# Will this change to a Trainium2 kernel pass its check?

The kernel runs 3 model parts in a row (internvit, dcn, santa) on the 8 cores of one Trainium2 chip. It is written with Tile and Bass and kept as a source tree under src/, which a build step joins into one file. The check builds it, runs it in the instruction-level simulator with the race detector on, and compares the outputs with a reference. The source before the change passes.

## The change

~~~diff
--- a/src/common/env.py
+++ b/src/common/env.py
@@ -1,6 +1,7 @@
 from src.common.consts import Consts
 from src.common.exchange import Exchange
 from src.common.order import Order
+from src.common.pipeline import Pipeline
 from src.common.rank import Rank
 from src.common.stream import Stream
 from src.common.tables import Tables
@@ -12,6 +13,7 @@
         self.rank = Rank(tc.nc)
         self.exchange = Exchange(tc)
         self.order = Order(tc)
+        self.pipeline = Pipeline(self)
         self.stream = Stream(self)
         self.tables = Tables(tc.nc)
         self.consts = Consts(tc.nc, arena)
--- a/src/common/evac.py
+++ b/src/common/evac.py
@@ -1,10 +1,7 @@
 from src.common.kinds import ACT, ALU
 from src.common.tables import GELU
 def copy(nc, engine, out, ps):
-    if engine == "act":
-        nc.scalar.copy(out, ps)
-    else:
-        nc.vector.tensor_copy(out, ps)
+    return nc.scalar.copy(out, ps) if engine == "act" else nc.vector.tensor_copy(out, ps)
 def biased(nc, engine, out, ps, bias):
     if engine == "act":
         nc.scalar.activation(out, ps, ACT.Identity, bias=bias)
@@ -22,5 +19,5 @@
         nc.vector.tensor_scalar(out, ps, bias, 0.0, ALU.add, ALU.max)
 def gelu(env, out, ps, bias):
     env.tables.use(GELU)
-    env.nc.scalar.activation(out, ps, ACT.Gelu_apprx_tanh, bias=bias)
+    return env.nc.scalar.activation(out, ps, ACT.Gelu_apprx_tanh, bias=bias)
 
--- /dev/null
+++ b/src/common/pipeline.py
@@ -0,0 +1,32 @@
+class Group:
+    def __init__(self, shape, parts, engine, evacuate, out):
+        self.shape, self.parts, self.engine, self.evacuate, self.out = shape, parts, engine, evacuate, out
+class Pipeline:
+    def __init__(self, env):
+        self.env = env
+        self.made = env.tc.alloc_semaphore("groups_made")
+        self.empty = {e: env.tc.alloc_semaphore(f"groups_emptied_{e}") for e in ("act", "dve")}
+    def run(self, name, groups, banks, reads):
+        nc, made, empty, done = self.env.nc, self.made, self.empty, {}
+        engines = {"act": nc.scalar, "dve": nc.vector}
+        counts, last = {"act": 0, "dve": 0}, []
+        tiles = [self.env.banks.take(b, groups[0].shape) for b in banks[: len(groups)]]
+        with self.env.tc.tile_critical(name=name, done=done):
+            for i, g in enumerate(groups):
+                ps = tiles[i % len(tiles)]
+                if i >= len(tiles):
+                    nc.tensor.wait_ge(*last[i - len(tiles)])
+                for n, (view, pairs) in enumerate(g.parts):
+                    for j, (lhsT, rhs) in enumerate(pairs):
+                        mm = nc.tensor.matmul(ps[view], lhsT, rhs, start=j == 0, stop=j == len(pairs) - 1)
+                mm.then_inc(made, 1)
+                engines[g.engine].wait_ge(made, i + 1)
+                counts[g.engine] += 1
+                g.evacuate(ps[:]).then_inc(empty[g.engine], 1)
+                last.append((empty[g.engine], counts[g.engine]))
+                done.setdefault(last[-1], []).append(g.out)
+            done.setdefault((made, len(groups)), []).extend(reads)
+            for e, n in counts.items():
+                if n:
+                    done[empty[e], n] += [t[:] for t in tiles]
+
--- a/src/common/transpose.py
+++ b/src/common/transpose.py
@@ -1,4 +1,4 @@
 def turn(env, out, in_):
     n = in_.shape[0]
-    env.nc.tensor.transpose(out, in_, env.consts.identity[:n, :n])
+    return env.nc.tensor.transpose(out, in_, env.consts.identity[:n, :n])
 
--- a/src/dcn/output.py
+++ b/src/dcn/output.py
@@ -6,7 +6,8 @@
     for g in (0, 1):
         ps = ring.next([OWN, 8, 128], BF16)
         for c in range(8):
-            turn(env, ps[:, c, :], env.sb["dcn_y1"][:, 8 * g + c, :])
+            last = turn(env, ps[:, c, :], env.sb["dcn_y1"][:, 8 * g + c, :])
         out.append(ps)
+    env.order.mark("dcn_y1", last)
     return out
 
--- a/src/internvit/mlp.py
+++ b/src/internvit/mlp.py
@@ -1,20 +1,26 @@
 from src.common import evac
-from src.common.matmul import accumulate
+from src.common.pipeline import Group
 from src.internvit.config import CHUNKS
-def up(env, half, ring, parts=range(4)):
+ALL = slice(None)
+def weights(env, name):
+    return [env.sb[f"{name}_{i}"][:] for i in range(4)]
+def up(env, half, banks, parts=range(4)):
     nc, sb = env.nc, env.sb
-    h2 = sb[f"iv_h2all{half}"]
+    h2, groups = sb[f"iv_h2all{half}"], []
     for m in parts:
-        ps = ring.next([128, 512])
-        first = accumulate(nc, ps[:], [(env.stream.chunk("iv_wup", c)[:, m * 128 : (m + 1) * 128], h2[:, :, c, :]) for c in range(CHUNKS)])
-        if m == 0:
-            env.order.mark(f"up{half}", first)
-        evac.gelu(env, sb[f"iv_hid{half}"][:, m, :], ps[:], sb["iv_bup"][:, m : m + 1])
-def down(env, half, ring, parts=range(CHUNKS)):
+        pairs = [(env.stream.chunk("iv_wup", c)[:, m * 128 : (m + 1) * 128], h2[:, :, c, :]) for c in range(CHUNKS)]
+        out, bias = sb[f"iv_hid{half}_{m}"][:], sb["iv_bup"][:, m : m + 1]
+        groups.append(Group([128, 512], [(ALL, pairs)], "act", lambda ps, out=out, bias=bias: evac.gelu(env, out, ps, bias), out))
+    env.pipeline.run(f"iv_up{half}_{parts[0]}", groups, banks, weights(env, "iv_wup") + [h2[:]])
+def down(env, half, banks):
     nc, sb = env.nc, env.sb
-    hid, part = sb[f"iv_hid{half}"], sb[f"iv_part{half}"]
-    for n in parts:
-        ps = ring.next([128, 8, 64])
-        accumulate(nc, ps[:], [(env.stream.chunk("iv_wdown", k)[:, n * 128 : (n + 1) * 128], hid[:, k, :]) for k in range(4)])
-        evac.copy(nc, "act" if n % 2 else "dve", part[:, :, n, :], ps[:])
+    part, groups = sb[f"iv_part{half}"], []
+    hid = [sb[f"iv_hid{half}_{k}"][:] for k in range(4)]
+    for n in range(CHUNKS):
+        pairs = [(env.stream.chunk("iv_wdown", k)[:, n * 128 : (n + 1) * 128], hid[k]) for k in range(4)]
+        engine, out = "act" if n % 2 else "dve", part[:, :, n, :]
+        def empty(ps, engine=engine, out=out):
+            return evac.copy(nc, engine, out, ps.rearrange("p (s t) -> p s t", t=64))
+        groups.append(Group([128, 512], [(ALL, pairs)], engine, empty, part[:]))
+    env.pipeline.run(f"iv_down{half}", groups, banks, weights(env, "iv_wdown") + hid)
 
--- a/src/internvit/plan.py
+++ b/src/internvit/plan.py
@@ -46,7 +46,8 @@
     out += halves("iv_inv_m", [128, 2, 64], F32, proj, normed)
     out += halves("iv_h2", [128, 8, 64], BF16, proj, down)
     out += halves("iv_h2all", [128, 8, 8, 64], BF16, ("load", "iv_proj1"), up)
-    out += halves("iv_hid", [128, 4, 512], BF16, up, down)
+    for m in range(4):
+        out += [Buf(f"iv_hid{b}_{m}", [128, 512], BF16, up[b], down[b]) for b in (0, 1)]
     out += halves("iv_part", [128, 8, 8, 64], BF16, down, ("dcn_first", "sa_norm"))
     out += halves("iv_recv", [128, 8, 512], BF16, ("iv_proj1", "dcn_deep2"), finish)
     out += halves("iv_yT", [128, 8, 64], BF16, finish, ("sa_norm", "sa_norm"))
--- a/src/santa/mlp.py
+++ b/src/santa/mlp.py
@@ -1,21 +1,27 @@
 from src.common import evac
-from src.common.matmul import accumulate
+from src.common.pipeline import Group
 from src.santa.config import CHUNKS, OWN
-def up(env, ring, parts):
+ALL = slice(None)
+def up(env, banks, parts):
     nc, sb = env.nc, env.sb
+    groups, hall = [], sb["sa_hall"]
     for m in parts:
-        ps = ring.next([128, 8, OWN])
-        first = accumulate(nc, ps[:], [(env.stream.chunk("sa_wup", c)[:, m * 128 : (m + 1) * 128], sb["sa_hall"][:, :, c, :]) for c in range(CHUNKS)])
-        if m == 0:
-            env.order.mark("sa_up", first)
-        evac.gelu(env, sb["sa_hid"][:, m, :].rearrange("p (r t) -> p r t", t=OWN), ps[:], env.vectors.col("santa_b_up", m))
-def down(env, ring):
+        pairs = [(env.stream.chunk("sa_wup", c)[:, m * 128 : (m + 1) * 128], hall[:, :, c, :]) for c in range(CHUNKS)]
+        out, bias = sb[f"sa_hid_{m}"][:], env.vectors.col("santa_b_up", m)
+        groups.append(Group([128, 8 * OWN], [(ALL, pairs)], "act", lambda ps, out=out, bias=bias: evac.gelu(env, out, ps, bias), out))
+    env.pipeline.run(f"sa_up_{parts[0]}", groups, banks, [sb[f"sa_wup_{c}"][:] for c in range(CHUNKS)] + [hall[:]])
+def down(env, banks):
     nc, sb = env.nc, env.sb
+    groups, part = [], sb["sa_part"]
+    hid = [sb[f"sa_hid_{k}"][:] for k in range(8)]
     for n in range(0, CHUNKS, 2):
-        ps = ring.next([128, 2, 8, OWN])
+        parts = []
         for u in (0, 1):
             cols = slice((n + u) * 128, (n + u + 1) * 128)
-            accumulate(nc, ps[:, u], [(env.stream.chunk("sa_wdown", k)[:, cols], sb["sa_hid"][:, k, :]) for k in range(8)])
-        out = sb["sa_part"][:, :, n : n + 2, :].rearrange("p s u t -> p u s t")
-        evac.copy(nc, "act" if n % 4 else "dve", out, ps[:])
+            parts.append(((ALL, u), [(env.stream.chunk("sa_wdown", k)[:, cols], hid[k]) for k in range(8)]))
+        engine, out = "act" if n % 4 else "dve", part[:, :, n : n + 2, :].rearrange("p s u t -> p u s t")
+        def empty(ps, engine=engine, out=out):
+            return evac.copy(nc, engine, out, ps.rearrange("p u (s t) -> p u s t", t=OWN))
+        groups.append(Group([128, 2, 8 * OWN], parts, engine, empty, part[:]))
+    env.pipeline.run("sa_down", groups, banks, [sb[f"sa_wdown_{k}"][:] for k in range(8)] + hid)
 
--- a/src/santa/plan.py
+++ b/src/santa/plan.py
@@ -1,13 +1,12 @@
 from src.common.arena import Buf
 from src.common.kinds import BF16, F32
 def buffers():
-    return [
+    return [Buf(f"sa_hid_{m}", [128, 192], BF16, "sa_up", "sa_down") for m in range(8)] + [
         Buf("sa_c", [128, 16, 24], BF16, "sa_norm", "sa_norm"),
         Buf("sa_sq", [128, 16, 24], BF16, "sa_norm", "sa_norm"),
         Buf("sa_inv", [128, 2, 24], F32, "sa_norm", "sa_norm"),
         Buf("sa_h", [128, 16, 24], BF16, "sa_norm", "sa_finish"),
         Buf("sa_hall", [128, 8, 16, 24], BF16, "dcn_deep2", "sa_up"),
-        Buf("sa_hid", [128, 8, 192], BF16, "sa_up", "sa_down"),
         Buf("sa_part", [128, 8, 16, 24], BF16, "sa_down", "sa_finish"),
         Buf("sa_recv", [128, 8, 384], BF16, "sa_norm", "sa_finish"),
         Buf("sa_yT", [128, 16, 24], BF16, "sa_finish", "sa_finish"),
--- a/src/schedule.py
+++ b/src/schedule.py
@@ -74,11 +74,11 @@
     iv_weights.own_rows(env)
     env.stream.enter("iv_norm", depth=8)
 def first_perceptron(env):
-    ring, small = env.banks.ring(0, 1, 2, 3, 4, 5), env.banks.ring(6, 7)
+    ring, small = (0, 1, 2, 3, 4, 5), env.banks.ring(6, 7)
     second = front.Project(env, 1, small)
     second.project()
     mlp.up(env, 0, ring, (0,))
-    env.stream.enter("iv_attend0", "iv_proj0", "iv_proj1", "iv_up0", depth=4, behind="up0")
+    env.stream.enter("iv_attend0", "iv_proj0", "iv_proj1", "iv_up0", depth=4, behind="proj1")
     second.center()
     mlp.up(env, 0, ring, (1,))
     second.send()
@@ -86,7 +86,7 @@
     mlp.down(env, 0, ring)
     send_part(env, 0)
 def second_perceptron(env):
-    ring, small = env.banks.ring(0, 1, 2, 3, 4, 5), env.banks.ring(6, 7)
+    ring, small = (0, 1, 2, 3, 4, 5), env.banks.ring(6, 7)
     mlp.up(env, 1, ring)
     finish.total(env, 0, small)
     env.exchange.gather(env.sb["dcn_xT"][:], env.sb["iv_yT0"][:], "R p c t -> S p R c t")
@@ -126,14 +126,14 @@
     slots = [LANDING[name].slot(env.sb, rank) for rank in range(CORES)]
     env.exchange.send_to_zero(slots, env.sb[name][:], env.sb[rows][:])
 def santa(env, turned):
-    ring, small = env.banks.ring(0, 1, 2, 5), env.banks.ring(6, 7)
+    ring, small = (0, 1, 2, 5), env.banks.ring(6, 7)
     sb = env.sb
     warm.keep(env, 5, 10, sb["sa_wup_0"][:, 0, 0:512])
     sa_mlp.up(env, ring, range(1))
-    env.stream.enter("dcn_deep3", "dcn_join", "sa_norm", "sa_up", "sa_down", depth=4, behind="sa_up")
+    env.stream.enter("dcn_deep3", "dcn_join", "sa_norm", "sa_up", "sa_down", depth=4, behind="dcn_y1")
     send_rows(env, turned)
     sa_mlp.up(env, ring, range(1, 8))
-    sa_mlp.down(env, env.banks.ring(0, 1, 2, 3, 4, 5))
+    sa_mlp.down(env, (0, 1, 2, 3, 4, 5))
     env.exchange.scatter(sb["sa_recv"][:], sb["sa_part"][:].rearrange("p s n t -> p s (n t)"))
     store(env, [(LANDING["y0_0"], env.outs[0], CUTS[0]), (LANDING["y0_1"], env.outs[0], CUTS[1])])
     warm.keep(env, 6, 14, sb["sa_wup_0"][:, 0, 0:512])
~~~

## Review

The diff replaces ring-based accumulation in the two perceptrons with a Pipeline class that uses manual semaphores inside a tile_critical block, and moves two stream holds from up0 and sa_up to proj1 and dcn_y1. The first question is how src/schedule.py orders the stages.

~~~text
$ cat -n src/schedule.py | sed -n '1,80p'
1	from contextlib import ExitStack
2	from src.common import consts, vectors, warm
3	from src.common.arena import Arena
4	from src.common.banks import Banks
5	from src.common.env import Env
6	from src.common.kinds import ENG, PSUM
7	from src.common.tables import LN_EXP
8	from src.common.outputs import Landing, store
9	from src.common.rank import CORES
10	from src.common.tokens import CUTS
11	from src.dcn import config as dcn_config
12	from src.dcn import first as dcn_first
13	from src.dcn import output as dcn_output
14	from src.dcn import plan as dcn_plan
15	from src.dcn import rest as dcn_rest
16	from src.dcn import weights as dcn_weights
17	from src.internvit import config as iv_config
18	from src.internvit import finish, front, mlp, qkv
19	from src.internvit import plan as iv_plan
20	from src.internvit import weights as iv_weights
21	from src.santa import config as sa_config
22	from src.santa import finish as sa_finish
23	from src.santa import mlp as sa_mlp
24	from src.santa import norm as sa_norm
25	from src.santa import plan as sa_plan
26	from src.santa import weights as sa_weights
27	STAGES = ["load", "iv_norm", "iv_attend0", "iv_proj0", "iv_proj1", "iv_up0", "iv_down0"]
28	STAGES += ["iv_up1", "iv_finish0", "iv_down1", "dcn_first", "dcn_deep2", "dcn_cross1", "dcn_deep3", "dcn_join"]
29	STAGES += ["sa_norm", "sa_up", "sa_down", "sa_finish"]
30	LANDING = {n: Landing(n, rows, width) for n, rows, width in (("y0_0", 64, 1024), ("y0_1", 64, 1024), ("y1", 64, 2048), ("y2", 24, 2048))}
31	def run(tc, ins, outs):
32	    with ExitStack() as stack:
33	        pool = stack.enter_context(tc.tile_pool(name="arena", bufs=1))
34	        psum = stack.enter_context(tc.tile_pool(name="banks", bufs=1, space=PSUM))
35	        weights = iv_weights.weights(ins) + dcn_weights.weights(ins) + sa_weights.weights(ins)
36	        bufs = consts.buffers(STAGES[0], STAGES[-1]) + vectors.buffers(STAGES[0], STAGES[-1])
37	        bufs += iv_plan.buffers() + dcn_plan.buffers() + sa_plan.buffers()
38	        bufs += [landing.buffer("sa_norm", "sa_finish") for landing in LANDING.values()]
39	        bufs += [b for w in weights for b in w.buffers()]
40	        env = Env(tc, ins, outs, Arena(pool, STAGES, bufs), Banks(psum))
41	        env.stream.add(iv_weights.first_loads(ins), weights)
42	        sb = env.sb
43	        stack.enter_context(tc.manual_schedule(engines={ENG.PE, ENG.Activation, ENG.DVE, ENG.Pool}))
44	        setup(env)
45	        with env.exchange.open([sb["iv_mixr0"][:], sb["iv_mixr1"][:], sb["iv_h2all0"][:]], 3, "first"):
46	            units = front.keys_and_values(env)
47	            folds = [lambda: dcn_first.fold(env, "dcn_wd1"), lambda: dcn_first.fold(env, "dcn_wc0"), lambda: dcn_first.bias_plus_one(env)]
48	            front.attention(env, units, folds)
49	        with env.exchange.open([sb["iv_h2all1"][:], sb["iv_recv0"][:]], 2, "second"):
50	            first_perceptron(env)
51	        with env.exchange.open([sb[n][:] for n in ("dcn_xT", "dcn_hid1r", "dcn_x1r")], 3, "third"):
52	            second_perceptron(env)
53	            dcn_columns(env)
54	        with env.exchange.open([sb["sa_hall"][:], sb["iv_recv1"][:]], 2, "fourth"):
55	            send_part(env, 1)
56	            columns, deep = dcn_tokens(env)
57	            sa_norm.apply(env, env.banks.ring(6, 7))
58	            env.exchange.gather(sb["sa_hall"][:], sb["sa_h"][:], "R p c t -> S p R c t")
59	        with env.exchange.open([sb["sa_recv"][:]] + [sb[n][:] for n in LANDING], 5, "fifth"):
60	            santa(env, rows_of_y0_and_y1(env, columns, deep))
61	def setup(env):
62	    env.tables.use(LN_EXP)
63	    env.stream.enter("load", depth=8)
64	    iv_weights.early_columns(env)
65	    qkv.prepare(env)
66	    for page, prefix, names in (
67	        (0, "internvit", iv_config.VECTORS),
68	        (0, "dcn", dcn_config.VECTORS),
69	        (1, "dcn", dcn_config.MORE_VECTORS),
70	        (1, "santa", sa_config.VECTORS),
71	    ):
72	        for v in names:
73	            env.vectors.load(page, f"{prefix}_{v}", env.ins[f"{prefix}_{v}"][:], env.nc.gpsimd)
74	    iv_weights.own_rows(env)
75	    env.stream.enter("iv_norm", depth=8)
76	def first_perceptron(env):
77	    ring, small = env.banks.ring(0, 1, 2, 3, 4, 5), env.banks.ring(6, 7)
78	    second = front.Project(env, 1, small)
79	    second.project()
80	    mlp.up(env, 0, ring, (0,))
~~~

Lines 27-60 show the stage list, a manual schedule over PE, Activation, DVE and Pool, and five exchange windows; Env is built before manual_schedule. The question now is what follows in first_perceptron, second_perceptron, dcn_tokens and santa, and what precedes each Pipeline run.

~~~text
$ cat -n src/schedule.py | sed -n '76,150p'
76	def first_perceptron(env):
77	    ring, small = env.banks.ring(0, 1, 2, 3, 4, 5), env.banks.ring(6, 7)
78	    second = front.Project(env, 1, small)
79	    second.project()
80	    mlp.up(env, 0, ring, (0,))
81	    env.stream.enter("iv_attend0", "iv_proj0", "iv_proj1", "iv_up0", depth=4, behind="up0")
82	    second.center()
83	    mlp.up(env, 0, ring, (1,))
84	    second.send()
85	    mlp.up(env, 0, ring, (2, 3))
86	    mlp.down(env, 0, ring)
87	    send_part(env, 0)
88	def second_perceptron(env):
89	    ring, small = env.banks.ring(0, 1, 2, 3, 4, 5), env.banks.ring(6, 7)
90	    mlp.up(env, 1, ring)
91	    finish.total(env, 0, small)
92	    env.exchange.gather(env.sb["dcn_xT"][:], env.sb["iv_yT0"][:], "R p c t -> S p R c t")
93	    mlp.down(env, 1, ring)
94	def send_part(env, half):
95	    env.exchange.scatter(env.sb[f"iv_recv{half}"][:], env.sb[f"iv_part{half}"][:].rearrange("p s n t -> p s (n t)"))
96	def dcn_columns(env):
97	    ring = env.banks.ring(0, 1, 2, 3, 4, 5)
98	    sb = env.sb
99	    dcn_first.own_columns(env)
100	    dcn_first.deep(env, ring)
101	    env.exchange.scatter(sb["dcn_hid1r"][:], sb["dcn_hid1"][:])
102	    dcn_first.cross(env, ring)
103	    env.exchange.scatter(sb["dcn_x1r"][:], sb["dcn_x1"][:])
104	def dcn_tokens(env):
105	    ring, small = env.banks.ring(0, 1, 2, 3, 4, 5), env.banks.ring(6, 7)
106	    dcn_rest.deep2(env, ring)
107	    env.stream.enter("iv_down0", "iv_up1", "iv_finish0", "iv_down1", "dcn_first", "dcn_deep2", depth=4, behind="dcn_wd2")
108	    columns = dcn_rest.cross1(env, ring, small)
109	    env.stream.enter("dcn_cross1", depth=4, behind="dcn_wc1")
110	    deep = dcn_rest.deep3(env, ring)
111	    dcn_rest.join(env, columns, deep, sa_config.MINE)
112	    return columns, deep
113	def rows_of_y0_and_y1(env, columns, deep):
114	    turned = [finish.turn_rows(env, 0, env.banks.ring(6))]
115	    finish.total(env, 1, env.banks.ring(7))
116	    for others in sa_config.OTHERS:
117	        dcn_rest.join(env, columns, deep, others)
118	    turned.append(finish.turn_rows(env, 1, env.banks.ring(7)))
119	    return turned + dcn_output.turn_rows(env, env.banks.ring(3, 4))
120	def send_rows(env, turned):
121	    for name, rows, banks in (("y0_0", "iv_rows0", turned[:1]), ("y0_1", "iv_rows1", turned[1:2]), ("y1", "dcn_rows", turned[2:])):
122	        for g, ps in enumerate(banks):
123	            env.nc.scalar.copy(env.sb[rows][:, g * 1024 : (g + 1) * 1024], ps[:].rearrange("p c d -> p (c d)"))
124	        send(env, name, rows)
125	def send(env, name, rows):
126	    slots = [LANDING[name].slot(env.sb, rank) for rank in range(CORES)]
127	    env.exchange.send_to_zero(slots, env.sb[name][:], env.sb[rows][:])
128	def santa(env, turned):
129	    ring, small = env.banks.ring(0, 1, 2, 5), env.banks.ring(6, 7)
130	    sb = env.sb
131	    warm.keep(env, 5, 10, sb["sa_wup_0"][:, 0, 0:512])
132	    sa_mlp.up(env, ring, range(1))
133	    env.stream.enter("dcn_deep3", "dcn_join", "sa_norm", "sa_up", "sa_down", depth=4, behind="sa_up")
134	    send_rows(env, turned)
135	    sa_mlp.up(env, ring, range(1, 8))
136	    sa_mlp.down(env, env.banks.ring(0, 1, 2, 3, 4, 5))
137	    env.exchange.scatter(sb["sa_recv"][:], sb["sa_part"][:].rearrange("p s n t -> p s (n t)"))
138	    store(env, [(LANDING["y0_0"], env.outs[0], CUTS[0]), (LANDING["y0_1"], env.outs[0], CUTS[1])])
139	    warm.keep(env, 6, 14, sb["sa_wup_0"][:, 0, 0:512])
140	    sa_finish.total(env, env.banks.ring(7))
141	    store(env, [(LANDING["y1"], env.outs[1], CUTS[0])], "sa_total")
142	    sa_finish.rows(env, small)
143	    send(env, "y2", "sa_rows")
144	    store(env, [(LANDING["y2"], env.outs[2], [(0, 24, 0)])])
~~~

This asks where the orders, marks and waits of Order, the stream's behind argument and every tile_critical or semaphore occur over the whole of src/.

~~~text
$ grep -rnE 'order\.|behind|tile_critical|alloc_semaphore|then_inc|wait_ge|sem_' src
src/internvit/proj.py:24:            env.order.mark(f"proj{half}", first)
src/internvit/mlp.py:11:            env.order.mark(f"up{half}", first)
src/internvit/front.py:62:        25: [first.project, lambda: env.stream.enter("iv_attend0", depth=8, behind="proj0")],
src/schedule.py:81:    env.stream.enter("iv_attend0", "iv_proj0", "iv_proj1", "iv_up0", depth=4, behind="up0")
src/schedule.py:107:    env.stream.enter("iv_down0", "iv_up1", "iv_finish0", "iv_down1", "dcn_first", "dcn_deep2", depth=4, behind="dcn_wd2")
src/schedule.py:109:    env.stream.enter("dcn_cross1", depth=4, behind="dcn_wc1")
src/schedule.py:133:    env.stream.enter("dcn_deep3", "dcn_join", "sa_norm", "sa_up", "sa_down", depth=4, behind="sa_up")
src/dcn/first.py:19:        env.order.mark(weight, first)
src/dcn/rest.py:12:        env.order.mark(weight, first)
src/common/outputs.py:16:    def store(self, env, out, cuts, behind):
src/common/outputs.py:22:                if behind:
src/common/outputs.py:23:                    env.order.hold(dma.ins, behind)
src/common/outputs.py:24:def store(env, jobs, behind=None):
src/common/outputs.py:27:            landing.store(env, out, cuts, behind)
src/common/stream.py:20:        self.sems = [env.tc.alloc_semaphore(f"stream{i}") for i in range(RING)]
src/common/stream.py:29:    def enter(self, *stages, depth=1, behind=None):
src/common/stream.py:34:            self.issue(now, depth, behind, f"stream_{stages[-1]}")
src/common/stream.py:35:    def issue(self, loads, depth, behind, name):
src/common/stream.py:37:        with self.env.tc.tile_critical(name=name, done=done) as section:
src/common/stream.py:38:            if behind:
src/common/stream.py:39:                self.env.order.hold(section, behind)
src/common/stream.py:42:                    nc.sync.wait_ge(*flying[-depth])
src/common/stream.py:46:                nc.sync.dma_start(out=out, in_=src).then_inc(sem, 16)
src/common/order.py:9:        self.tc.add_manual_dep(inst, self.marks[name].name, SYNC, reason=f"held behind {name}")
src/common/exchange.py:13:            sent = len(self.sources) * self.tc.nc.gpsimd.remote_dma_broadcast_local_sem_inc
src/santa/mlp.py:10:            env.order.mark("sa_up", first)
src/santa/finish.py:13:            env.order.mark("sa_total", part)
src/build.py:187:        order.append(name)
~~~

The grep shows marks in proj.py, mlp.py, first.py, rest.py and finish.py, and holds in order.py, stream.py and outputs.py. The question now is what Stream.enter and issue wait on.

~~~text
$ cat -n src/common/stream.py | sed -n '1,75p'
1	from collections import Counter
2	from src.common.arena import Buf
3	from src.common.kinds import BF16
4	RING = 8
5	class Weight:
6	    def __init__(self, name, w, need, last, per=1, early="load"):
7	        self.name, self.w, self.per = name, w, per
8	        self.k, self.n = w.shape
9	        self.early, self.need, self.last = early, need, last
10	    def buffers(self):
11	        shape = [128, self.per, self.n]
12	        return [Buf(f"{self.name}_{i}", shape, BF16, None, self.last, self.need, self.early) for i in range(self.k // 128 // self.per)]
13	    def loads(self):
14	        rows = 128 * self.per
15	        for i in range(self.k // rows):
16	            yield f"{self.name}_{i}", self.w[i * rows : (i + 1) * rows, :].rearrange("(c p) n -> p c n", p=128)
17	class Stream:
18	    def __init__(self, env):
19	        self.env = env
20	        self.sems = [env.tc.alloc_semaphore(f"stream{i}") for i in range(RING)]
21	        self.turn = 0
22	        self.waiting, self.per = [], {}
23	    def add(self, first, weights):
24	        self.per = {w.name: w.per for w in weights}
25	        self.waiting = first + [load for w in weights for load in w.loads()]
26	    def chunk(self, name, c):
27	        per = self.per[name]
28	        return self.env.sb[f"{name}_{c // per}"][:, c % per, :]
29	    def enter(self, *stages, depth=1, behind=None):
30	        born = self.env.sb.plan.born
31	        now = [(self.env.sb[name][:], src) for name, src in self.waiting if born[name] in stages]
32	        self.waiting = [(name, src) for name, src in self.waiting if born[name] not in stages]
33	        if now:
34	            self.issue(now, depth, behind, f"stream_{stages[-1]}")
35	    def issue(self, loads, depth, behind, name):
36	        nc, counts, flying, done = self.env.nc, Counter(), [], {}
37	        with self.env.tc.tile_critical(name=name, done=done) as section:
38	            if behind:
39	                self.env.order.hold(section, behind)
40	            for out, src in loads:
41	                if len(flying) >= depth:
42	                    nc.sync.wait_ge(*flying[-depth])
43	                sem = self.sems[self.turn % RING]
44	                self.turn += 1
45	                counts[sem.num] += 16
46	                nc.sync.dma_start(out=out, in_=src).then_inc(sem, 16)
47	                flying.append((sem, counts[sem.num]))
48	                done[flying[-1]] = [out]
~~~

The new code takes banks by Banks.take and reads PSUM tiles through Pipeline. The question is how take and next allocate a bank.

~~~text
$ cat -n src/common/banks.py | sed -n '1,40p'
1	from src.common.kinds import F32, size_of
2	BANK_BYTES = 2048
3	class Banks:
4	    def __init__(self, pool):
5	        self.pool = pool
6	        self.count = 0
7	    def take(self, bank, shape, dtype=F32):
8	        n = size_of(dtype)
9	        for d in shape[1:]:
10	            n *= d
11	        self.count += 1
12	        tag = f"bank{bank}x{-(-n // BANK_BYTES)}"
13	        return self.pool.tile(list(shape), dtype, name=f"{tag}_{self.count}", tag=tag, offset=bank * BANK_BYTES)
14	    def ring(self, *ids):
15	        return Ring(self, ids)
16	class Ring:
17	    def __init__(self, banks, ids):
18	        self.banks, self.ids, self.turn = banks, ids, 0
19	    def next(self, shape, dtype=F32):
20	        bank = self.ids[self.turn % len(self.ids)]
21	        self.turn += 1
22	        return self.banks.take(bank, shape, dtype)
~~~

The buffer plan names stages for each Buf, such as iv_hid from up to down. The question is how Arena places buffers and whether its tiles share memory with others.

~~~text
$ cat -n src/common/arena.py | sed -n '1,80p'
1	import random
2	from src.common.kinds import size_of
3	ALIGN = 64
4	SMALL = 2048
5	PROLOGUE = 2
6	LIMIT = 207 * 1024
7	class Buf:
8	    def __init__(self, name, shape, dtype, first, last, need=None, early=None):
9	        self.name, self.shape, self.dtype, self.first, self.last = name, list(shape), dtype, first, last
10	        self.need, self.early = need, early
11	    def bytes(self):
12	        n = size_of(self.dtype)
13	        for d in self.shape[1:]:
14	            n *= d
15	        return -(-n // ALIGN) * ALIGN
16	class Plan:
17	    def __init__(self, bufs, stages, seed):
18	        self.at = {s: i for i, s in enumerate(stages)}
19	        self.stages = stages
20	        self.placed, self.offset, self.born = [], {}, {}
21	        fixed = [b for b in bufs if b.first is not None]
22	        random.Random(seed).shuffle(fixed)
23	        fixed.sort(key=lambda b: (self.at[b.last] < PROLOGUE, -b.bytes()))
24	        fits = all(self.put(b, self.at[b.first]) for b in fixed)
25	        born, self.lateness = 0, 0 if fits else float("inf")
26	        for b in bufs if fits else ():
27	            if b.first is None:
28	                tries = range(max(born, self.at[b.early]), self.at[b.need] + 1)
29	                born = next((s for s in tries if self.put(b, s)), len(stages))
30	                self.lateness += born * b.bytes() if born < len(stages) else float("inf")
31	    def put(self, b, born):
32	        last, n = self.at[b.last], b.bytes()
33	        assert born <= last, b.name
34	        busy = sorted((o, o + m) for o, m, lo, hi in self.placed if lo <= last and born <= hi)
35	        gaps, end = [], 0
36	        for o, e in busy + [(LIMIT, LIMIT)]:
37	            if o - end >= n:
38	                gaps.append((end, o))
39	            end = max(end, e)
40	        if not gaps:
41	            return False
42	        spot = gaps[-1][1] - n if n < SMALL and b.first is not None else gaps[0][0]
43	        self.placed.append((spot, n, born, last))
44	        self.offset[b.name], self.born[b.name] = spot, self.stages[born]
45	        return True
46	def best_plan(bufs, stages, tries=200):
47	    plan = min((Plan(bufs, stages, seed) for seed in range(tries)), key=lambda p: p.lateness)
48	    assert plan.lateness < float("inf"), "arena: no plan fits"
49	    return plan
50	class Arena:
51	    def __init__(self, pool, stages, bufs):
52	        self.pool = pool
53	        self.bufs = {b.name: b for b in bufs}
54	        assert len(self.bufs) == len(bufs), "two buffers of one name"
55	        self.plan = best_plan(bufs, stages)
56	        self.tiles = {}
57	    def __getitem__(self, name):
58	        if name not in self.tiles:
59	            b = self.bufs[name]
60	            self.tiles[name] = self.pool.tile(b.shape, b.dtype, name=name, tag=name, offset=self.plan.offset[name])
61	        return self.tiles[name]
~~~

The stream issues its loads in a tile_critical with counts from zero each time, the banks are pool tiles at fixed offsets, and arena tiles are placed by stage lifetimes. The Pipeline passes a done dictionary to tile_critical, keyed by a semaphore and a count, and the docs folder may explain it in prose. This asks which docs pages describe tile_critical bodies.

~~~text
$ grep -rnE 'tile_critical|done=' docs
(library or docs, not printed)
~~~

The docs grep points to docs/trainium-docs/programming-models/02-tile.md lines 118-160. Which waits does a section with done= make, per tile and per engine, at its entry and after its end?

~~~text
$ cat -n docs/trainium-docs/programming-models/02-tile.md | sed -n '114,170p'
(library or docs, not printed)
~~~

Lines 118-170 of 02-tile.md say that the body gets no waits between its own instructions, that the body's use of a tile is over once every value it is listed under is reached, and that a left-out tensor written by the context brings the drains back with a warning. Biases iv_bup and santa_b_up are read in the new body and are not listed. This asks which lines of src/ read or write them, or iv_hid, sa_hid, iv_part, sa_part, sa_hall or iv_h2all.

~~~text
$ grep -rnE 'iv_hid|sa_hid|iv_part|sa_part|sa_hall|iv_h2all|dcn_y1|iv_bup|santa_b_up' src
src/internvit/mlp.py:6:    h2 = sb[f"iv_h2all{half}"]
src/internvit/mlp.py:12:        evac.gelu(env, sb[f"iv_hid{half}"][:, m, :], ps[:], sb["iv_bup"][:, m : m + 1])
src/internvit/mlp.py:15:    hid, part = sb[f"iv_hid{half}"], sb[f"iv_part{half}"]
src/internvit/front.py:15:        self.env.exchange.gather(sb[f"iv_h2all{half}"][:], sb[f"iv_h2{half}"][:], "R p c t -> S p R c t")
src/internvit/plan.py:24:        Buf("iv_bup", [128, 4], F32, "iv_norm", "iv_up1"),
src/internvit/plan.py:48:    out += halves("iv_h2all", [128, 8, 8, 64], BF16, ("load", "iv_proj1"), up)
src/internvit/plan.py:49:    out += halves("iv_hid", [128, 4, 512], BF16, up, down)
src/internvit/plan.py:50:    out += halves("iv_part", [128, 8, 8, 64], BF16, down, ("dcn_first", "sa_norm"))
src/internvit/fold.py:9:    nc.vector.tensor_add(sb["iv_bup"][:], ps[:], vec.cols("internvit_b_up"))
src/schedule.py:45:        with env.exchange.open([sb["iv_mixr0"][:], sb["iv_mixr1"][:], sb["iv_h2all0"][:]], 3, "first"):
src/schedule.py:49:        with env.exchange.open([sb["iv_h2all1"][:], sb["iv_recv0"][:]], 2, "second"):
src/schedule.py:54:        with env.exchange.open([sb["sa_hall"][:], sb["iv_recv1"][:]], 2, "fourth"):
src/schedule.py:58:            env.exchange.gather(sb["sa_hall"][:], sb["sa_h"][:], "R p c t -> S p R c t")
src/schedule.py:95:    env.exchange.scatter(env.sb[f"iv_recv{half}"][:], env.sb[f"iv_part{half}"][:].rearrange("p s n t -> p s (n t)"))
src/schedule.py:137:    env.exchange.scatter(sb["sa_recv"][:], sb["sa_part"][:].rearrange("p s n t -> p s (n t)"))
src/dcn/output.py:9:            turn(env, ps[:, c, :], env.sb["dcn_y1"][:, 8 * g + c, :])
src/dcn/plan.py:18:        Buf("dcn_y1", [128, 16, 64], BF16, "dcn_join", "sa_finish"),
src/dcn/rest.py:51:        nc.vector.tensor_add(sb["dcn_y1"][:, half, tokens], deep[g][:, :, tokens], t[:, half, :])
src/santa/norm.py:4:    return env.sb["dcn_y1"][:, :, MINE]
src/santa/config.py:7:SHARDED = {"santa_w_up": 1, "santa_b_up": 0, "santa_w_down": 0}
src/santa/mlp.py:8:        first = accumulate(nc, ps[:], [(env.stream.chunk("sa_wup", c)[:, m * 128 : (m + 1) * 128], sb["sa_hall"][:, :, c, :]) for c in range(CHUNKS)])
src/santa/mlp.py:11:        evac.gelu(env, sb["sa_hid"][:, m, :].rearrange("p (r t) -> p r t", t=OWN), ps[:], env.vectors.col("santa_b_up", m))
src/santa/mlp.py:18:            accumulate(nc, ps[:, u], [(env.stream.chunk("sa_wdown", k)[:, cols], sb["sa_hid"][:, k, :]) for k in range(8)])
src/santa/mlp.py:19:        out = sb["sa_part"][:, :, n : n + 2, :].rearrange("p s u t -> p u s t")
src/santa/plan.py:9:        Buf("sa_hall", [128, 8, 16, 24], BF16, "dcn_deep2", "sa_up"),
src/santa/plan.py:10:        Buf("sa_hid", [128, 8, 192], BF16, "sa_up", "sa_down"),
src/santa/plan.py:11:        Buf("sa_part", [128, 8, 16, 24], BF16, "sa_down", "sa_finish"),
~~~

The grep shows iv_bup written in fold.py line 9 and the vectors page read in santa/mlp.py. The new streams are held behind proj1 and dcn_y1. Which instruction does proj.py mark under proj1?

~~~text
$ cat -n src/internvit/proj.py | sed -n '1,60p'
1	from src.common.kinds import BF16, repeat
2	from src.common.matmul import accumulate
3	from src.common.norms import ColumnNorm
4	from src.common.tokens import OWN
5	from src.common.transpose import turn
6	from src.internvit.config import CHUNKS, EPS
7	def scaled_biases(env):
8	    nc, sb, vec = env.nc, env.sb, env.vectors
9	    nc.vector.tensor_mul(sb["iv_lsb_a"][:], vec.cols("internvit_ls_a"), vec.cols("internvit_b_o"))
10	    nc.vector.tensor_mul(sb["iv_lsb_m"][:], vec.cols("internvit_ls_m"), vec.cols("internvit_b_down"))
11	def residual(env, half, ring):
12	    nc, sb = env.nc, env.sb
13	    ps = ring.next([128, CHUNKS, OWN], BF16)
14	    for c in range(CHUNKS):
15	        turn(env, ps[:, c, :], sb["iv_own"][:, half, c * 128 : (c + 1) * 128])
16	    nc.vector.tensor_add(sb[f"iv_xb{half}"][:], ps[:], repeat(sb["iv_lsb_a"][:], 2, OWN))
17	    nc.vector.tensor_add(sb[f"iv_xbb{half}"][:], sb[f"iv_xb{half}"][:], repeat(sb["iv_lsb_m"][:], 2, OWN))
18	def project(env, half, ring):
19	    nc, sb, vec = env.nc, env.sb, env.vectors
20	    ps = ring.next([128, CHUNKS, OWN])
21	    for m in range(CHUNKS):
22	        first = accumulate(nc, ps[:, m, :], [(env.stream.chunk("iv_wo", r)[:, m * 128 : (m + 1) * 128], sb[f"iv_mixr{half}"][:, r, :]) for r in range(8)])
23	        if m == 0:
24	            env.order.mark(f"proj{half}", first)
25	    tmp = sb[f"iv_tmp{half}"]
26	    nc.vector.tensor_mul(tmp[:], ps[:], vec.spread("internvit_ls_a", OWN))
27	    nc.vector.tensor_add(sb[f"iv_x1{half}"][:], tmp[:], sb[f"iv_xb{half}"][:])
28	def keep(env, half):
29	    sb = env.sb
30	    env.nc.vector.tensor_add(sb[f"iv_x1b{half}"][:], sb[f"iv_tmp{half}"][:], sb[f"iv_xbb{half}"][:])
31	class Norm:
32	    def __init__(self, env, half, ring):
33	        x1, c, sq, inv, self.h2 = (env.sb[f"iv_{n}{half}"][:] for n in ("x1", "c", "sq", "inv_m", "h2"))
34	        self.columns = ColumnNorm(env, x1, ring.next([128, 2, OWN]), inv, c, sq, EPS)
35	    def center(self):
36	        self.columns.mean()
37	        self.columns.squares()
38	    def scale(self):
39	        self.columns.variance()
40	        self.columns.scale(self.h2)
~~~

The bias of the Santa perceptron comes from env.vectors.col. Does col return a slice of a tile, and which engines write that tile?

~~~text
$ cat -n src/common/vectors.py | sed -n '1,60p'
1	from src.common.arena import Buf
2	from src.common.kinds import BF16, F32, P, repeat
3	PAGES = 2
4	def buffers(first, last):
5	    out = []
6	    for i in range(PAGES):
7	        out += [Buf(f"vec_rows{i}", [P, P], BF16, first, last), Buf(f"vec_cols{i}", [P, P], F32, first, last)]
8	    return out
9	class Vectors:
10	    def __init__(self, env):
11	        self.env, self.at, self.used = env, {}, [0] * PAGES
12	        for i in range(PAGES):
13	            env.nc.vector.memset(env.sb[f"vec_rows{i}"][:], 0.0)
14	    def load(self, page, name, ap, queue):
15	        n, start = ap.shape[0] // P, self.used[page]
16	        rows = self.env.sb[f"vec_rows{page}"][start : start + n, :]
17	        queue.dma_start(out=rows, in_=ap.rearrange("(c p) -> c p", p=P))
18	        self.at[name] = (page, start, n)
19	        self.used[page] += n
20	        assert self.used[page] <= P
21	    def turn(self, page, ring):
22	        env = self.env
23	        ps = ring.next([P, P], BF16)
24	        env.nc.tensor.transpose(ps[:], env.sb[f"vec_rows{page}"][:], env.consts.identity[:])
25	        env.nc.vector.tensor_copy(env.sb[f"vec_cols{page}"][:], ps[:])
26	    def cols(self, name):
27	        page, start, n = self.at[name]
28	        return self.env.sb[f"vec_cols{page}"][:, start : start + n]
29	    def col(self, name, c=0):
30	        return self.cols(name)[:, c : c + 1]
31	    def spread(self, name, width):
32	        return repeat(self.cols(name), 2, width)
33	    def bias_pair(self, name, c, width):
34	        page, start, _ = self.at[name]
35	        one = self.env.consts.identity[:, start + c : start + c + 1]
36	        return self.env.sb[f"vec_rows{page}"][:], one.broadcast_to([P, width])
~~~

Both biases are left out of done. The second stream is now held behind dcn_y1, marked in turn_rows. The question is how deep keeps its banks up to the join calls in src/dcn/rest.py.

~~~text
$ cat -n src/dcn/rest.py | sed -n '1,60p'
1	from src.common.kinds import ACT
2	from src.common.matmul import accumulate
3	from src.common.norms import ColumnNorm
4	from src.common.tokens import OWN
5	from src.dcn.config import EPS
6	def chunk(env, out, weight, x, biases, m):
7	    cols = slice(m * 128, (m + 1) * 128)
8	    pairs = [(env.stream.chunk(weight, c)[:, cols], part) for c, part in enumerate(x)]
9	    pairs += [env.vectors.bias_pair(b, m, OWN) for b in biases]
10	    first = accumulate(env.nc, out, pairs)
11	    if m == 0:
12	        env.order.mark(weight, first)
13	def deep2(env, ring):
14	    x = [env.sb["dcn_hid1r"][:, r, 64 * j : 64 * j + 64] for r in range(8) for j in (0, 1)]
15	    ps = ring.next([128, 8, OWN])
16	    for m in range(8):
17	        chunk(env, ps[:, m, :], "dcn_wd2", x, ["dcn_b_d2"], m)
18	    env.nc.scalar.activation(env.sb["dcn_hid2"][:], ps[:], ACT.Relu)
19	def cross1(env, ring, small):
20	    nc, sb = env.nc, env.sb
21	    x = [sb["dcn_x1r"][:, r, 64 * j : 64 * j + 64] for r in range(8) for j in (0, 1)]
22	    for g in (0, 1):
23	        ps = ring.next([128, 8, OWN])
24	        for m in range(8):
25	            chunk(env, ps[:, m, :], "dcn_wc1", x, ["dcn_b_c1"], 8 * g + m)
26	        x2 = sb["dcn_x2"][:, 8 * g : 8 * g + 8, :]
27	        nc.vector.tensor_mul(x2, ps[:], sb["iv_yT0"][:])
28	        nc.vector.tensor_add(x2, x2, sb["dcn_x1r"][:, 4 * g : 4 * g + 4].rearrange("p r (j t) -> p (r j) t", t=OWN))
29	    x2, inv, c, sq = (sb[f"dcn_{n}"][:] for n in ("x2", "inv", "c", "sq"))
30	    columns = ColumnNorm(env, x2, small.next([128, 2, OWN]), inv, c, sq, EPS)
31	    columns.mean()
32	    columns.squares()
33	    columns.variance()
34	    columns.gain(env.vectors.spread("dcn_g_n", OWN))
35	    return columns
36	def deep3(env, ring):
37	    x = [env.sb["dcn_hid2"][:, c, :] for c in range(8)]
38	    out = []
39	    for g in (0, 1):
40	        ps = ring.next([128, 8, OWN])
41	        for m in range(8):
42	            chunk(env, ps[:, m, :], "dcn_wd3", x, ["dcn_b_d3", "dcn_b_n"], 8 * g + m)
43	        out.append(ps)
44	    return out
45	def join(env, columns, deep, tokens):
46	    nc, sb = env.nc, env.sb
47	    t = sb["dcn_t"][:, :, tokens]
48	    columns.scale(t, tokens)
49	    for g in (0, 1):
50	        half = slice(8 * g, 8 * g + 8)
51	        nc.vector.tensor_add(sb["dcn_y1"][:, half, tokens], deep[g][:, :, tokens], t[:, half, :])
~~~

The lines read showed vec_cols and iv_bup written by DVE, and banks 3 and 4 for deep released after the joins. 02-tile.md line 160 is the rule on left-out tensors. Still open are the exact reach of that drain for iv_bup and vec_cols, and the placement that Plan chooses with the split hid buffers. Does the changed kernel pass the check?

## Verdict

1. The change puts four perceptron phases into tile_critical sections with done=, splits both hid buffers, and holds two streams behind proj1 and dcn_y1.
2. Before, Tile ordered each matmul and evacuation. Now made orders PE before the evacuation, and empty orders a bank's reuse; in iv down, group 6 waits for group 0's DVE count. Each key's semaphore is raised by one engine, and 02-tile.md line 157 adds the entry count.
3. Hid is listed at its gelu's count; weights, h2all or sa_hall, and hid as input at the last made count; banks and part at the evacuation counts. Line 153 of 02-tile.md orders later users on them.
4. Banks: deep and the turned DCN rows use 3 and 4 (deep3 is the fourth and fifth ring turn). Santa up takes 0, 1, 2, 5; down takes 0, 1, 2, 3, 4 and 5, with 3 and 4 after send_rows is traced.
5. Holds: proj.py line 24 marks proj1 before line 81 of schedule.py; turn_rows marks dcn_y1 before santa. Both loads may start earlier, but Tile still waits for earlier users of their bytes.
6. iv_bup and vec_cols are read but unlisted. Line 160 likely keeps drains.
7. Open, and weighing most: Plan may place weights differently, since 1024 and 384 byte buffers go to the top gap. A weight born too late for its first read could give a bad read or stop the build (arena.py line 48); lives and sums are unchanged, so this is unlikely.

Forecast: passes.

## The check

~~~text
tile_stack_internvit_dcn_santa.py: 46 modules, 1288 lines
Relative error of output 0 in the simulator: 3.241e-03
Relative error of output 1 in the simulator: 5.237e-03
Relative error of output 2 in the simulator: 5.907e-03
1 passed
~~~

## What the pass rests on

The run passed with relative errors up to 5.907e-03; the printed output does not show what became of the drain and placement questions. The wait that guards bank reuse in pipeline.py is the candidate. Where do the docs describe the race detector and its RaceCondition?

~~~text
$ grep -rnE 'RaceCondition|race detector|vector clock' docs
(library or docs, not printed)
~~~

What are the lines of Pipeline.run around the wait on last?

~~~text
$ cat -n src/common/pipeline.py | sed -n '1,32p'
1	class Group:
2	    def __init__(self, shape, parts, engine, evacuate, out):
3	        self.shape, self.parts, self.engine, self.evacuate, self.out = shape, parts, engine, evacuate, out
4	class Pipeline:
5	    def __init__(self, env):
6	        self.env = env
7	        self.made = env.tc.alloc_semaphore("groups_made")
8	        self.empty = {e: env.tc.alloc_semaphore(f"groups_emptied_{e}") for e in ("act", "dve")}
9	    def run(self, name, groups, banks, reads):
10	        nc, made, empty, done = self.env.nc, self.made, self.empty, {}
11	        engines = {"act": nc.scalar, "dve": nc.vector}
12	        counts, last = {"act": 0, "dve": 0}, []
13	        tiles = [self.env.banks.take(b, groups[0].shape) for b in banks[: len(groups)]]
14	        with self.env.tc.tile_critical(name=name, done=done):
15	            for i, g in enumerate(groups):
16	                ps = tiles[i % len(tiles)]
17	                if i >= len(tiles):
18	                    nc.tensor.wait_ge(*last[i - len(tiles)])
19	                for n, (view, pairs) in enumerate(g.parts):
20	                    for j, (lhsT, rhs) in enumerate(pairs):
21	                        mm = nc.tensor.matmul(ps[view], lhsT, rhs, start=j == 0, stop=j == len(pairs) - 1)
22	                mm.then_inc(made, 1)
23	                engines[g.engine].wait_ge(made, i + 1)
24	                counts[g.engine] += 1
25	                g.evacuate(ps[:]).then_inc(empty[g.engine], 1)
26	                last.append((empty[g.engine], counts[g.engine]))
27	                done.setdefault(last[-1], []).append(g.out)
28	            done.setdefault((made, len(groups)), []).extend(reads)
29	            for e, n in counts.items():
30	                if n:
31	                    done[empty[e], n] += [t[:] for t in tiles]
~~~

The docs grep pointed to 02-psum.md line 206: the simulator's race detector reports unordered accesses of two engines to one quadrant of a PSUM bank. pipeline.py lines 17-18 are where PE waits for the evacuation of a bank before using it again. Does the kernel still pass without that wait?

Lines 17-18 of src/common/pipeline.py make PE wait until the bank's earlier group is evacuated. iv_down0 has eight groups on six banks, so group 6 returns to bank 0, which DVE empties for group 0. Tile does not order the body's instructions against each other, and within the body the made semaphore makes the evacuating engine wait for PE. Without lines 17-18, no wait in the body orders group 6's first matmul behind DVE's copy of group 0, so the race detector should report a data race on that bank.

~~~diff
--- a/src/common/pipeline.py
+++ b/src/common/pipeline.py
@@ -14,8 +14,6 @@
         with self.env.tc.tile_critical(name=name, done=done):
             for i, g in enumerate(groups):
                 ps = tiles[i % len(tiles)]
-                if i >= len(tiles):
-                    nc.tensor.wait_ge(*last[i - len(tiles)])
                 for n, (view, pairs) in enumerate(g.parts):
                     for j, (lhsT, rhs) in enumerate(pairs):
                         mm = nc.tensor.matmul(ps[view], lhsT, rhs, start=j == 0, stop=j == len(pairs) - 1)
~~~

Data race: the build should succeed, and the simulator's race detector should stop the run on a PSUM bank in iv_down0, between PE's matmul of group 6 and DVE's copy of group 0.

~~~text
tile_stack_internvit_dcn_santa.py: 46 modules, 1286 lines
E   concourse.bass_interp.WorkerRaceCondition: Worker process crashed during simulation: 1 (exit code 1), 2 (exit code 1), 3 (exit code 1), 4 (exit code 1), 5 (exit code 1), 6 (exit code 1), 7 (exit code 1), 8 (exit code 1)
E   Worker 1 raised bass_rust.PsumBankConflict: PSUM bank conflict (core 0): PE WRITE(bank0x1_101_1351) and the earlier DVE READ(bank0x1_101_1351) both use PSUM bank 0, partitions 0-31, and nothing orders them: the earlier instruction is DVE instruction #129 and engine PE is only synchronized with DVE instructions through #126. Two engines may not access one 2048-byte PSUM bank within the same 32-partition quadrant at the same time, reads included and whether or not their bytes overlap (here partitions 0-127 on DVE and 0-127 on PE): the bank is one single-ported RAM per partition and the hardware does not arbitrate. On trn2 the NEFF runs to completion and NRT reports TRAINIUM_NC_ERROR_TYPE_PSUM_COLLISION (NRT_EXEC_COMPLETED_WITH_ERR, code 1004), a colliding read can return corrupted data and a colliding Activation or DVE write is mostly dropped; measured for every pairing of a PE write, an Activation read or write and a DVE read or write in one block, clean across quadrants and across banks. Order the two with a semaphore wait, or put them on different banks. (neuron-cc's scheduler f
E   Prior Instruction I-1364 : DVE TensorCopy wait:S[groups_emptied_act]>=4 out=[dt.bfloat16@iv_part0_1350_set:[[4096, 128], [512, 8], [1, 64]]] in=[dt.float32@bank0x1_101_1351_set:[[512, 128], [1, 512]]]  update:S[groups_emptied_dve]++1 layer=timed_kernel
E   Current Instruction I-1395 :  PE Matmult out=[dt.float32@bank0x1_101_1351_set:[[512, 128], [1, 512]]] in=[dt.bfloat16@iv_hid0_0_1247_set:[[512, 128], [1, 512]], dt.bfloat16@iv_wdown_0_142_set+768:[[1024, 128], [1, 128]]] start_tensor_calc=True stop_tensor_calc=False tile_size=(128, 128) tile_position=(0, 0)  layer=timed_kernel
E   Prior READ AP: PhysicalAccessPattern(ap=[[512, 128], [1, 512]], offset=0, dtype=dt.float32, dynamic_ap_info=None, memref='bank0x1_101_1351', memsetref='bank0x1_101_1351_set', shape_register=None, bass_ap=None)
E   Current WRITE AP: PhysicalAccessPattern(ap=[[512, 128], [1, 512]], offset=0, dtype=dt.float32, dynamic_ap_info=None, memref='bank0x1_101_1351', memsetref='bank0x1_101_1351_set', shape_register=None, bass_ap=None)
E   Prior Instruction Traceback:
E     File "test_sim_stack_internvit_dcn_santa.py", line 1161, in test_tile_stack_internvit_dcn_santa
E       _rtest()
E     File "test_sim_stack_internvit_dcn_santa.py", line 867, in test_tile_stack_internvit_dcn_santa
E       _ret = tile_stack_internvit_dcn_santa_kernel(tc, ins, outs)
E     File "src/main.py:14, in tile_stack_internvit_dcn_santa_kernel
E       schedule__run(tc, ins, outs)
E     File "src/schedule.py:50, in schedule__run
E       schedule__first_perceptron(env)
E     File "src/schedule.py:86, in schedule__first_perceptron
E       internvit_mlp__down(env, 0, ring)
E     File "src/internvit/mlp.py:25, in internvit_mlp__down
E       env.pipeline.run(f"iv_down{half}", groups, banks, internvit_mlp__weights(env, "iv_wdown") + hid)
E     File "src/common/pipeline.py:23, in run
E       g.evacuate(ps[:]).then_inc(empty[g.engine], 1)
E     File "src/internvit/mlp.py:23, in empty
E       return common_evac__copy(nc, engine, out, ps.rearrange("p (s t) -> p s t", t=64))
E     File "src/common/evac.py:4, in common_evac__copy
E       return nc.scalar.copy(out, ps) if engine == "act" else nc.vector.tensor_copy(out, ps)
E   Current Instruction Traceback:
E     File "test_sim_stack_internvit_dcn_santa.py", line 1161, in test_tile_stack_internvit_dcn_santa
E       _rtest()
E     File "test_sim_stack_internvit_dcn_santa.py", line 867, in test_tile_stack_internvit_dcn_santa
E       _ret = tile_stack_internvit_dcn_santa_kernel(tc, ins, outs)
E     File "src/main.py:14, in tile_stack_internvit_dcn_santa_kernel
E       schedule__run(tc, ins, outs)
E     File "src/schedule.py:50, in schedule__run
E       schedule__first_perceptron(env)
E     File "src/schedule.py:86, in schedule__first_perceptron
E       internvit_mlp__down(env, 0, ring)
E     File "src/internvit/mlp.py:25, in internvit_mlp__down
E       env.pipeline.run(f"iv_down{half}", groups, banks, internvit_mlp__weights(env, "iv_wdown") + hid)
E     File "src/common/pipeline.py:19, in run
E       mm = nc.tensor.matmul(ps[view], lhsT, rhs, start=j == 0, stop=j == len(pairs) - 1)
E   (The other workers' errors are in this exception's `raised`, and on stderr.)
1 failed
~~~

## Why

In src/common/pipeline.py, lines 17-18 make PE wait on groups_emptied_act or groups_emptied_dve before a group reuses a bank within one Pipeline.run. In src/internvit/mlp.py, down runs eight groups on six banks, so group 6 returns to bank 0, which DVE empties for group 0. With the wait the changed kernel passed. With only those lines removed, all eight workers crashed, and worker 1 raised PsumBankConflict: PE's matmul, reading iv_wdown_0 at offset 768 (6 times 128), was unordered with DVE's earlier copy from bank 0 into iv_part0. The runs do not isolate the groups_made wait, done lists, unlisted biases, split hid buffers or moved stream holds. In these runs, the kernel held where PE's reuse of a bank was ordered behind its earlier evacuation, and failed where nothing ordered the two.

Read before the verdict: src/schedule.py:1-80, src/schedule.py:76-150, src/common/stream.py:1-75, src/common/banks.py:1-40, src/common/arena.py:1-80, docs/trainium-docs/programming-models/02-tile.md:114-170, src/internvit/proj.py:1-60, src/common/vectors.py:1-60, src/dcn/rest.py:1-60.
